# Will this change to a Trainium2 kernel pass its check?

The kernel runs 3 model parts in a row (vith, stable3, phimoe) on the 8 cores of one Trainium2 chip. It is written with Tile and Bass and kept as a source tree under src/, which a build step joins into one file. The check builds it, runs it in the instruction-level simulator with the race detector on, and compares the outputs with a reference. The source before the change passes.

## The change

~~~diff
--- a/src/common/sections.py
+++ b/src/common/sections.py
@@ -4,12 +4,12 @@
         "qkT P w_o w_up w_down own b_o b_down xo got mix mT h2 h2T x1 all2 h2r hid0 hid1 part0 part1 part2 inbox y0 n1 nT row3 "
         "bcol rows4 angles raw3 w3 tmp3 alln hn w_o3 gates gates_f chosen chosen_b count route pick pick_g back gates_all "
         "chosen_all w_gate0 w_gate1 w_gate1b w_upm cs sn P3a0 P3a1 P3b0 P3b1 part3 qkT3 qk3 v3 mix3 inbox3 mT3 rot turn "
-        "w_dn_b backs0 backs1 "
+        "w_dn_b backs "
     ).split(),
     "second": (
         "eye low lowT sel colf eps st mv rcp y0 row3 rows4 w3 hn w_o3 pick w_gate0 w_gate1 w_gate1b w_upm cs sn P3a0 P3a1 "
-        "P3b0 P3b1 part3 y1 qkT3 qk3 v3 mix3 inbox3 mT3 rot turn w_dn_b w_dn_a h hall y1b hid_rows sg hid4 hxT yx backs0 "
-        "backs1 res inbox4 y2 "
+        "P3b0 P3b1 part3 y1 qkT3 qk3 v3 mix3 inbox3 mT3 rot turn w_dn_b w_dn_a h hall y1b hid_rows sg hid4 hxT yx backs "
+        "res inbox4 y2 "
     ).split(),
 }
 def tiles(k, name):
--- a/src/phimoe/finish.py
+++ b/src/phimoe/finish.py
@@ -12,12 +12,12 @@
     s, T, pe, dve = k.s, k.t, k.pe, k.dve
     out = k.pd[d % 2][:, 0, :256]
     if i == 0:
-        pe.wait_ge(s.r_b, 2 * GAIN)
+        pe.wait_ge(s.r_b, GAIN)
         pe.wait_ge(s.r_m, GAIN)
         dve.wait_ge(s.r_res, GAIN)
     pe.wait_ge(s.d_free, max(d - 1, 0))
     for r in range(8):
-        op = pe.matmul(out, (T.backs0, T.backs1)[i][:, r, :], T.inbox4[:, r, :], start=r == 0, stop=r == 7)
+        op = pe.matmul(out, T.backs[:, r, i * 128 : i * 128 + 128], T.inbox4[:, r, :], start=r == 0, stop=r == 7)
     op.then_inc(s.d_full, 1)
     dve.wait_ge(s.d_full, d + 1)
     dve.tensor_tensor(T.y2[:, i], out, T.res[:, i], OP.add).then_inc(s.d_free, 1)
--- a/src/phimoe/plan.py
+++ b/src/phimoe/plan.py
@@ -25,9 +25,8 @@
     "sg": (48128, (128, 448), F32, 8, 8),
     "hid4": (29696, (128, 4, 128), BF, 8, 8),
     "hxT": (25600, (128, 16, 128), BF, 8, 8),
-    "yx": (53504, (128, 2048), BF, 8, 9),
-    "backs0": (50944, (128, 8, 128), BF, 6, 9),
-    "backs1": (162816, (128, 8, 128), BF, 6, 9),
+    "yx": (55040, (128, 2048), BF, 8, 9),
+    "backs": (50944, (128, 8, 256), BF, 6, 9),
     "inbox4": (200576, (128, 8, 256), BF, 8, 9),
     "res": (198528, (128, 2, 256), BF, 7, 9),
     "y2": (199552, (128, 2, 256), BF, 8, 9),
--- a/src/phimoe/route.py
+++ b/src/phimoe/route.py
@@ -50,9 +50,7 @@
     dve.tensor_copy(T.back[:], flipped(k.pd[d % 2])).then_inc(s.d_free, 1)
     return d + 1
 def send(k):
-    T = k.t
-    for i, backs in enumerate((T.backs0, T.backs1)):
-        push(k, backs[:], T.back[:, i * 128 : i * 128 + 128], k.s.r_b, k.s.t_y, repeat="R p n -> S p R n")
+    push(k, k.t.backs[:], k.t.back[:], k.s.r_b, k.s.t_y, repeat="R p n -> S p R n")
 def flipped(slot):
     return slot[:, 0, :128].bitcast(BF)
 def flip_back(k, slot):
--- a/src/schedule.py
+++ b/src/schedule.py
@@ -8,7 +8,7 @@
 def settle(k):
     s, pool = k.s, k.pool
     vith_sends = (s.t_mix, 2), (s.t_h2, 3), (s.t_n, 2), (s.t_p0, 2), (s.t_p1, 2), (s.t_p2, 2)
-    other_sends = (s.t_q0, 4), (s.t_q1, 4), (s.t_h, 1), (s.t_m, 1), (s.t_y, 9), (s.t_cr, 3), (s.hello, 1)
+    other_sends = (s.t_q0, 4), (s.t_q1, 4), (s.t_h, 1), (s.t_m, 1), (s.t_y, 8), (s.t_cr, 3), (s.hello, 1)
     for sem, n in vith_sends + other_sends:
         pool.wait_ge(sem, SENT * n)
 def store(k, out, src):
--- a/src/stable3/plan.py
+++ b/src/stable3/plan.py
@@ -11,7 +11,7 @@
     "alln": (190336, (128, 2, 8, 10, 32), BF, 4, 6),
     "hn": (200576, (128, 10, 512), BF, 4, 7),
     "w_o3": (16384, (128, 3, 2560), BF, 5, 7),
-    "P3a0": (53504, (128, 2, 384), BF, 5, 7),
+    "P3a0": (162816, (128, 2, 384), BF, 5, 7),
     "P3a1": (55040, (128, 2, 384), BF, 5, 7),
     "P3b0": (56576, (128, 2, 512), BF, 5, 7),
     "P3b1": (186496, (128, 2, 512), BF, 6, 7),
--- a/src/vith/plan.py
+++ b/src/vith/plan.py
@@ -14,7 +14,7 @@
     "P": (16384, (128, 2, 6, 768), BF, 1, 1),
     "w_o": (75776, (128, 10, 1280), BF, 0, 2),
     "w_up": (139776, (128, 10, 640), BF, 0, 4),
-    "w_down": (152576, (128, 5, 1280), BF, 0, 5),
+    "w_down": (152576, (128, 5, 1280), BF, 0, 4),
     "own": (165376, (96, 1280), BF, 0, 2),
     "b_o": (205696, (96, 1280), BF, 0, 2),
     "b_down": (208256, (96, 1280), BF, 0, 3),
@@ -27,7 +27,7 @@
     "x1": (178816, (96, 1280), F32, 2, 6),
     "all2": (16384, (128, 3, 8, 10, 2, 16), BF, 2, 4),
     "h2r": (183936, (128, 2, 1280), BF, 2, 3),
-    "hid0": (50944, (128, 5, 256), BF, 3, 5),
+    "hid0": (50944, (128, 5, 256), BF, 3, 4),
     "hid1": (53504, (128, 5, 256), BF, 3, 4),
     "part0": (56064, (128, 1280), BF, 3, 4),
     "part1": (58624, (128, 1280), BF, 3, 6),
~~~

## Review

The diff merges backs0 and backs1 into one tile backs at 50944, moves yx to 55040 and P3a0 to 162816, and shortens w_down and hid0. Starting from the hunk in src/phimoe/plan.py: which tiles of this plan lie in the bytes from 50944 to 59136, and what do the last two numbers of each row say?

~~~text
$ cat -n src/phimoe/plan.py | sed -n '1,60p'
1	from concourse import mybir
2	from src.common.types import BF, F32
3	from src.phimoe.config import PIECES
4	TENSORS = {
5	    "gates": (8352, (128, 2, 2), BF, 0, 8),
6	    "gates_all": (8896, (128, 2, 16), BF, 0, 8),
7	    "chosen_all": (8960, (128, 2, 16), BF, 4, 8),
8	    "gates_f": (11808, (128, 4), F32, 4, 8),
9	    "chosen": (11840, (128, 4), F32, 4, 8),
10	    "chosen_b": (11872, (128, 4), BF, 4, 8),
11	    "count": (11904, (128, 1), mybir.dt.int32, 4, 8),
12	    "route": (11936, (128, 72), F32, 4, 8),
13	    "pick": (12224, (128, 2, 128), BF, 4, 8),
14	    "pick_g": (12736, (128, 2, 128), BF, 4, 8),
15	    "back": (13248, (128, 256), BF, 4, 8),
16	    "w_gate0": (75776, (128, 16, 448), BF, 3, 8),
17	    "w_gate1": (90112, (128, 12, 448), BF, 3, 8),
18	    "w_gate1b": (100864, (128, 4, 448), BF, 4, 8),
19	    "w_upm": (104448, (128, 2, 16, 448), BF, 4, 8),
20	    "w_dn_b": (62720, (128, 3, 2048), BF, 7, 8),
21	    "w_dn_a": (31744, (128, 4, 2048), BF, 8, 8),
22	    "h": (58624, (64, 2048), BF, 7, 7),
23	    "hall": (190336, (128, 2, 2048), BF, 7, 8),
24	    "hid_rows": (4768, (128, 512), BF, 8, 8),
25	    "sg": (48128, (128, 448), F32, 8, 8),
26	    "hid4": (29696, (128, 4, 128), BF, 8, 8),
27	    "hxT": (25600, (128, 16, 128), BF, 8, 8),
28	    "yx": (53504, (128, 2048), BF, 8, 9),
29	    "backs0": (50944, (128, 8, 128), BF, 6, 9),
30	    "backs1": (162816, (128, 8, 128), BF, 6, 9),
31	    "inbox4": (200576, (128, 8, 256), BF, 8, 9),
32	    "res": (198528, (128, 2, 256), BF, 7, 9),
33	    "y2": (199552, (128, 2, 256), BF, 8, 9),
34	    "part4": (133120, (128, 2, 2048), BF, 8, 9),
35	    "yx2": (141312, (128, 2048), BF, 8, 9),
36	    "extra": (145408, (128, 2048), BF, 8, 9),
37	    "back2": (149504, (128, 256), BF, 8, 9),
38	}
39	EARLY = ["g_p", "b_p", "gates", "gates_all"]
40	FIRST = [f"gate0{i}" for i in range(PIECES)] + [f"gate1{i}" for i in range(PIECES - 2)]
41	MIDDLE = [f"gate1{i}" for i in range(PIECES - 2, PIECES)] + [f"up{x}{i}" for i in range(2) for x in range(2)]
42	MIDDLE_B = [f"up{x}{i}" for i in range(2, PIECES) for x in range(2)]
43	LATE_B = [f"dn1{j}" for j in range(3)]
44	LATE_A = [f"dn0{j}{h}" for j in range(3) for h in range(2)] + ["dn03", "dn13"]
~~~

The printed rows put yx (src/phimoe/plan.py:28) at 8 to 9 and h (line 22) at 58624, stage 7 to 7; moved yx covers 55040 to 59136 (2048 BF columns, 4096 bytes), so it now overlaps h by 512 bytes. Those lines do not explain the last two numbers. Starting from src/common/sections.py in the diff: how does tiles() use the two names lists and the stage numbers?

~~~text
$ cat -n src/common/sections.py | sed -n '1,50p'
1	TILES = {
2	    "first": (
3	        "eye low lowT one_row sel cols colf eps st mv rcp upper one_all zero b_qkv row_qkv bcol_a hT xn w_raw w_qkv xs qk v "
4	        "qkT P w_o w_up w_down own b_o b_down xo got mix mT h2 h2T x1 all2 h2r hid0 hid1 part0 part1 part2 inbox y0 n1 nT row3 "
5	        "bcol rows4 angles raw3 w3 tmp3 alln hn w_o3 gates gates_f chosen chosen_b count route pick pick_g back gates_all "
6	        "chosen_all w_gate0 w_gate1 w_gate1b w_upm cs sn P3a0 P3a1 P3b0 P3b1 part3 qkT3 qk3 v3 mix3 inbox3 mT3 rot turn "
7	        "w_dn_b backs0 backs1 "
8	    ).split(),
9	    "second": (
10	        "eye low lowT sel colf eps st mv rcp y0 row3 rows4 w3 hn w_o3 pick w_gate0 w_gate1 w_gate1b w_upm cs sn P3a0 P3a1 "
11	        "P3b0 P3b1 part3 y1 qkT3 qk3 v3 mix3 inbox3 mT3 rot turn w_dn_b w_dn_a h hall y1b hid_rows sg hid4 hxT yx backs0 "
12	        "backs1 res inbox4 y2 "
13	    ).split(),
14	}
15	def tiles(k, name):
16	    return [getattr(k.t, n)[:] for n in TILES[name]] + [p[:] for p in k.pa + k.pd]
17	def marked(k, name):
18	    k.pe.sem_inc(k.s.mark, 1)
19	    return {(k.s.mark, 1): tiles(k, name)}
20	def finished(k, name, a, d):
21	    return {use: tiles(k, name) for use in ((k.s.a_full, a), (k.s.a_free, a), (k.s.d_full, d), (k.s.d_free, d))}
~~~

tiles() turns names into access patterns for the maps that marked() and finished() return; it places no memory, and the meaning of the stage numbers is still open. Starting from the diff's tile names: which lines of src name h, yx, backs, P3a0, w_down, hid0 as tiles, and where are the TENSORS rows placed?

~~~text
$ grep -rnE 'T\.(h|yx|backs[01]?|w_down|hid0)\b|t\.(h|yx|w_down|hid0)\b|P3a0|TENSORS|w_down|hid0|\.backs' src
src/main.py:10:    spec |= {"vith_w_down": rows, "stable3_w_o": rows}
src/stable3/plan.py:2:TENSORS = {
src/stable3/plan.py:14:    "P3a0": (53504, (128, 2, 384), BF, 5, 7),
src/stable3/attend.py:9:    return ((T.P3a0, T.P3a1), (T.P3b0, T.P3b1))[i % 2][b]
src/common/arena.py:2:from src.common.consts import TENSORS as CONSTS
src/common/arena.py:3:from src.phimoe.plan import TENSORS as PHIMOE
src/common/arena.py:4:from src.stable3.plan import TENSORS as STABLE3
src/common/arena.py:5:from src.vith.plan import TENSORS as VITH
src/common/sections.py:4:        "qkT P w_o w_up w_down own b_o b_down xo got mix mT h2 h2T x1 all2 h2r hid0 hid1 part0 part1 part2 inbox y0 n1 nT row3 "
src/common/sections.py:6:        "chosen_all w_gate0 w_gate1 w_gate1b w_upm cs sn P3a0 P3a1 P3b0 P3b1 part3 qkT3 qk3 v3 mix3 inbox3 mT3 rot turn "
src/common/sections.py:10:        "eye low lowT sel colf eps st mv rcp y0 row3 rows4 w3 hn w_o3 pick w_gate0 w_gate1 w_gate1b w_upm cs sn P3a0 P3a1 "
src/common/consts.py:3:TENSORS = {
src/vith/mlp.py:8:    return (k.t.hid0, k.t.hid1)[g % 2]
src/vith/mlp.py:32:    pe.wait_ge(s.ld[N["w_down"] % 16], 16 * (N["w_down"] // 16 + 1))
src/vith/mlp.py:44:                op = pe.matmul(ps[:, h, :320], hidden(k, g)[:, f, i * 128 : i * 128 + 128], T.w_down[:, f, lo : lo + 320], start=f == 0, stop=f == HID - 1)
src/vith/plan.py:2:TENSORS = {
src/vith/plan.py:17:    "w_down": (152576, (128, 5, 1280), BF, 0, 5),
src/vith/plan.py:30:    "hid0": (50944, (128, 5, 256), BF, 3, 5),
src/vith/plan.py:43:THIRD = ["w_up", "w_down"]
src/vith/load.py:50:    load(k, "w_down", k.t.w_down[:], k.ins["vith_w_down"].rearrange("(p j) n -> p j n", p=128))
src/phimoe/experts.py:110:        (eng.copy if eng is k.act else eng.tensor_copy)(k.t.yx[:, c * 512 : c * 512 + 512], slot[:, 0, :]).then_inc(free, 1)
src/phimoe/norm.py:12:    norm.center(k, n, k.t.y1[ROWS, :2048], ROWS, k.t.h[ROWS, :])
src/phimoe/norm.py:14:    push(k, k.t.hall[:], k.t.h[ROWS, :], k.s.r_h, k.s.t_h, repeat="R (i p) n -> S (R p) i n", sizes={"i": 2})
src/phimoe/route.py:54:    for i, backs in enumerate((T.backs0, T.backs1)):
src/phimoe/plan.py:4:TENSORS = {
src/phimoe/finish.py:10:    push(k, k.t.inbox4[:], k.t.yx[:], k.s.r_m, k.s.t_m, rearrange="R p (S n) -> S p R n", sizes={"S": 8})
src/phimoe/finish.py:20:        op = pe.matmul(out, (T.backs0, T.backs1)[i][:, r, :], T.inbox4[:, r, :], start=r == 0, stop=r == 7)
src/phimoe/load.py:39:    t, w = k.t, k.ins["phimoe_w_down"]
src/phimoe/load.py:46:    t, w = k.t, k.ins["phimoe_w_down"]
~~~

The grep gives the readers of w_down and hid0 at src/vith/mlp.py:44, the yx writer at src/phimoe/experts.py:110, and the h users at src/phimoe/norm.py:12 and 14; the TENSORS rows are imported in src/common/arena.py:2-5. From that import: what does the arena do with the offset and the two stage numbers, and does it reject overlaps?

~~~text
$ cat -n src/common/arena.py | sed -n '1,60p'
1	from concourse import mybir
2	from src.common.consts import TENSORS as CONSTS
3	from src.phimoe.plan import TENSORS as PHIMOE
4	from src.stable3.plan import TENSORS as STABLE3
5	from src.vith.plan import TENSORS as VITH
6	BASE, END = 16640, 229344
7	TABLE = {**CONSTS, **VITH, **STABLE3, **PHIMOE}
8	def size(shape, dtype):
9	    n = mybir.dt.size(dtype)
10	    for d in shape[1:]:
11	        n *= d
12	    return n
13	def check_plan():
14	    rows = [(o, o + size(sh, dt), a, b, n) for n, (o, sh, dt, a, b) in TABLE.items()]
15	    for i, (lo, hi, a, b, n) in enumerate(rows):
16	        assert lo % 32 == 0 and BASE + hi <= END, (n, lo, hi)
17	        for lo2, hi2, a2, b2, m in rows[:i]:
18	            assert hi <= lo2 or hi2 <= lo or b < a2 or b2 < a, f"{n} {lo}-{hi} phases {a}-{b} and {m} {lo2}-{hi2} phases {a2}-{b2}"
19	def place(k):
20	    check_plan()
21	    nc = k.nc
22	    k.close.enter_context(nc.sbuf_tensor("arena", [128, END - BASE], mybir.dt.uint8))
23	    k.t = type("Tensors", (), {})()
24	    for name, (offset, shape, dtype, _, _) in TABLE.items():
25	        setattr(k.t, name, nc.alloc_sbuf_tensor_at(name, list(shape), dtype, offset=BASE + offset))
26	    k.pa, k.pd = ([nc.alloc_psum_tensor(f"{r}{i}", [128, 2, 512], mybir.dt.float32) for i in range(2)] for r in ("pa", "pd"))
27	def deep(k, a):
28	    return (k.pa[0], k.pd[0], k.pa[1], k.pd[1])[a % 4], max(a - 3, 0)
~~~

From src/phimoe/norm.py:12 and 14 named in the grep result: which send semaphore does the push that sends h carry, and does anything near it wait for that send to have read the tile?

~~~text
$ cat -n src/phimoe/norm.py | sed -n '1,50p'
1	from src.common import norm
2	from src.common.exchange import SENT, push
3	from src.phimoe.config import ROWS
4	def root(k, n, after_a):
5	    for c in range(4):
6	        k.dve.wait_ge(k.s.a_free, after_a[c // 2])
7	        last = norm.part(k, n, k.t.y1[ROWS, :2048], ROWS, 2048, [c])
8	    norm.root(k, n, ROWS, last)
9	def send(k, n):
10	    for sem in (k.s.t_p1, k.s.t_p2):
11	        k.dve.wait_ge(sem, 2 * SENT)
12	    norm.center(k, n, k.t.y1[ROWS, :2048], ROWS, k.t.h[ROWS, :])
13	    k.pool.wait_ge(k.s.n_xn, n + 1)
14	    push(k, k.t.hall[:], k.t.h[ROWS, :], k.s.r_h, k.s.t_h, repeat="R (i p) n -> S (R p) i n", sizes={"i": 2})
~~~

src/common/arena.py:13-18 checks alignment and bounds and refuses two rows only where both their bytes and their declared stages overlap, so yx (8 to 9) over h (7 to 7) is accepted, and no runtime wait is added; src/phimoe/norm.py:14 sends h with send semaphore t_h, and its lines show no wait for that send. From src/phimoe/experts.py:110, the yx writer: which engine writes yx, in what order, and is there a wait on t_h ahead of it?

~~~text
$ cat -n src/phimoe/experts.py | sed -n '60,125p'
60	def ring(k, q, a, d):
61	    s = k.s
62	    return ((k.act, s.a_free, s.a_full, a, k.pa[a % 2]), (k.dve, s.d_free, s.d_full, d, k.pd[d % 2]))[q % 2]
63	def gather(k, a, d):
64	    s = k.s
65	    k.pe.wait_ge(s.r_h, GAIN)
66	    for q in range(4):
67	        eng, free, full, n, slot = ring(k, q, a, d)
68	        k.pe.wait_ge(free, max(n - 1, 0))
69	        multiply(k, gather_pieces(k, slot, q)).then_inc(full, 1)
70	        eng.wait_ge(full, n + 1)
71	        gathered(k, eng, slot, q).then_inc(free, 1)
72	        a, d = a + (q % 2 == 0), d + q % 2
73	    return a, d
74	def clear(k):
75	    k.dve.memset(k.t.hid_rows[:, UNITS:], 0.0)
76	    k.dve.memset(k.t.hid4[:64, 3, 64:], 0.0)
77	def gates(k, a, d):
78	    s, T, pe, act, slot = k.s, k.t, k.pe, k.act, k.pa[a % 2]
79	    landed(k, "up17")
80	    for q, (free, n) in enumerate(((s.a_free, a - 1), (s.d_free, d - 1), (s.a_free, a), (s.d_free, d))):
81	        pe.wait_ge(free, n)
82	        op = multiply(k, unit_pieces(k, slot, "gate", range(4 * q, 4 * q + 4)))
83	    op.then_inc(s.a_full, 1)
84	    act.wait_ge(s.a_full, a + 1)
85	    act.activation(T.sg[:], slot[:, 0, :UNITS], FN.Silu).then_inc(s.a_free, 1)
86	    return a + 1
87	def hidden(k, d, after_a):
88	    s, T, pe, dve = k.s, k.t, k.pe, k.dve
89	    pe.wait_ge(s.d_free, max(d - 1, 0))
90	    multiply(k, unit_pieces(k, k.pd[d % 2], "up")).then_inc(s.d_full, 1)
91	    dve.wait_ge(s.a_free, after_a)
92	    dve.wait_ge(s.d_full, d + 1)
93	    dve.tensor_tensor(T.hid_rows[:, :UNITS], T.sg[:], k.pd[d % 2][:, 0, :UNITS], OP.mult).then_inc(s.d_free, 1)
94	    return d + 1
95	def units(k, d):
96	    s = k.s
97	    k.pe.wait_ge(s.d_free, d)
98	    flip_units(k, k.pd[d % 2]).then_inc(s.d_full, 1)
99	    k.dve.wait_ge(s.d_full, d + 1)
100	    flipped_units(k, k.dve.tensor_copy, k.pd[d % 2]).then_inc(s.d_free, 1)
101	    return d + 1
102	def down(k, a, d):
103	    landed(k, "dn13")
104	    k.pe.wait_ge(k.s.d_free, d)
105	    for c in range(4):
106	        eng, free, full, n, slot = ring(k, c + 1, a, d)
107	        k.pe.wait_ge(free, max(n - 1, 0))
108	        multiply(k, down_pieces(k, slot, c)).then_inc(full, 1)
109	        eng.wait_ge(full, n + 1)
110	        (eng.copy if eng is k.act else eng.tensor_copy)(k.t.yx[:, c * 512 : c * 512 + 512], slot[:, 0, :]).then_inc(free, 1)
111	        a, d = a + c % 2, d + (c % 2 == 0)
112	    return a, d
~~~

src/phimoe/norm.py:14 shows t_h and r_h on the send. From those names and the other semaphores of the diff: which lines of src wait on or increment t_h, r_h, r_b, t_y, r_m, t_m, t_q0, t_q1, t_p0, t_p1 and r_res?

~~~text
$ grep -rnE '\b(t_h|r_h|r_b|t_y|r_m|t_m|t_q0|t_q1|t_p0|t_p1|r_res)\b|GAIN =|SENT =' src
src/stable3/order.py:60:        k.act.wait_ge(k.s.t_p0, 2 * SENT)
src/stable3/finish.py:23:    push(k, dst, k.t.y1[32:64, :], k.s.r_y10, k.s.t_y, repeat="R (i p) n -> S i R p n", sizes={"i": 2})
src/stable3/finish.py:27:    push(k, dst, k.t.y1b[64:96, :], k.s.r_y11, k.s.t_y, repeat="R (i p) n -> S i R p n", sizes={"i": 2})
src/stable3/out_proj.py:18:    ps, sent = ps[n % 2], (s.t_q0, s.t_q1)[i % 2]
src/stable3/out_proj.py:45:    scatter_tile(k, T.inbox3[:, i % 2, cols], T.part3[:, i % 2, cols], (s.r_in2, s.r_in3)[h], (s.t_q0, s.t_q1)[i % 2])
src/schedule.py:10:    vith_sends = (s.t_mix, 2), (s.t_h2, 3), (s.t_n, 2), (s.t_p0, 2), (s.t_p1, 2), (s.t_p2, 2)
src/schedule.py:11:    other_sends = (s.t_q0, 4), (s.t_q1, 4), (s.t_h, 1), (s.t_m, 1), (s.t_y, 9), (s.t_cr, 3), (s.hello, 1)
src/schedule.py:37:        k.sp.wait_ge(s.t_q1, 4 * SENT)
src/common/exchange.py:2:GAIN = 16
src/common/exchange.py:3:PAIR_GAIN = 32
src/common/exchange.py:4:SENT = 16
src/common/sems.py:15:    "r_in0", "r_in1", "r_in2", "r_in3", "r_m",
src/common/sems.py:16:    "r_n1", "r_n2", "r_h", "r_b", "r_res",
src/common/sems.py:18:    "t_mix", "t_h2", "t_n", "t_h", "t_y", "t_cr",
src/common/sems.py:19:    "t_p0", "t_p1", "t_p2", "t_q0", "t_q1", "t_m",
src/vith/mlp.py:10:    return ((k.t.part0[:], k.s.t_p0), (k.t.part1[:], k.s.t_p1), (k.t.part2[:], k.s.t_p2))[m % 3]
src/vith/finish.py:21:    push(k, dst, src, (k.s.r_y00, k.s.r_y01)[u > 0], k.s.t_y, repeat="R (i p) n -> S i R p n", sizes={"i": 2 * groups})
src/phimoe/experts.py:65:    k.pe.wait_ge(s.r_h, GAIN)
src/phimoe/norm.py:10:    for sem in (k.s.t_p1, k.s.t_p2):
src/phimoe/norm.py:14:    push(k, k.t.hall[:], k.t.h[ROWS, :], k.s.r_h, k.s.t_h, repeat="R (i p) n -> S (R p) i n", sizes={"i": 2})
src/phimoe/route.py:55:        push(k, backs[:], T.back[:, i * 128 : i * 128 + 128], k.s.r_b, k.s.t_y, repeat="R p n -> S p R n")
src/phimoe/finish.py:6:    push(k, k.t.res[:], k.t.y1[ROWS, :2048], k.s.r_res, k.s.t_y, rearrange="R (i p) (S n) -> S (R p) i n", sizes={"i": 2, "S": 8})
src/phimoe/finish.py:10:    push(k, k.t.inbox4[:], k.t.yx[:], k.s.r_m, k.s.t_m, rearrange="R p (S n) -> S p R n", sizes={"S": 8})
src/phimoe/finish.py:15:        pe.wait_ge(s.r_b, 2 * GAIN)
src/phimoe/finish.py:16:        pe.wait_ge(s.r_m, GAIN)
src/phimoe/finish.py:17:        dve.wait_ge(s.r_res, GAIN)
src/phimoe/finish.py:28:    push(k, dst, k.t.y2[:, i], (k.s.r_y20, k.s.r_y21)[i], k.s.t_y, repeat="R p n -> S p R n")
src/phimoe/load.py:40:    for sem in (k.s.t_p1, k.s.t_p2, k.s.t_q1):
~~~

The grep answered that in src t_h appears in src/phimoe/norm.py:14, the settle list of src/schedule.py:11 and the name list; ring() makes chunk 3 of down an act copy, waiting only for PE. The wait on the core's own r_h (experts.py:65) is one order that remains. From push in src/common/exchange.py: what does it issue, and do its lines show what its receive count proves?

~~~text
$ cat -n src/common/exchange.py | sed -n '1,60p'
1	from src.common.types import ALL
2	GAIN = 16
3	PAIR_GAIN = 32
4	SENT = 16
5	def hello(k):
6	    k.pool.remote_sem_update_broadcast(k.s.hello, k.s.t_cr, bir_kernel_barrier=ALL)
7	def push(k, dst, src, recv, sent, **pattern):
8	    k.pool.remote_dma_broadcast_einops(dst, src, recv, sent, **pattern)
9	def scatter_tile(k, inbox, part, recv, sent):
10	    push(k, inbox, part, recv, sent, rearrange="R (S p) n -> S (R p) n")
11	def credit(k, sem):
12	    k.pool.remote_sem_update_broadcast(sem, k.s.t_cr)
~~~

From src/schedule.py:37, where sp waits for t_q1: in which order do the vith, stable3 and phimoe parts run, and does a t_h wait stand before settle?

~~~text
$ cat -n src/schedule.py | sed -n '1,80p'
1	from src.common.exchange import PAIR_GAIN, SENT
2	from src.common.sections import finished, marked
3	from src.common.types import BF
4	from src.phimoe import further
5	from src.phimoe import order as phimoe
6	from src.stable3 import order as stable3
7	from src.vith import order as vith
8	def settle(k):
9	    s, pool = k.s, k.pool
10	    vith_sends = (s.t_mix, 2), (s.t_h2, 3), (s.t_n, 2), (s.t_p0, 2), (s.t_p1, 2), (s.t_p2, 2)
11	    other_sends = (s.t_q0, 4), (s.t_q1, 4), (s.t_h, 1), (s.t_m, 1), (s.t_y, 9), (s.t_cr, 3), (s.hello, 1)
12	    for sem, n in vith_sends + other_sends:
13	        pool.wait_ge(sem, SENT * n)
14	def store(k, out, src):
15	    k.nc.sync.dma_start(out=out, in_=src, cond=k.pid == 0)
16	def store_rows(k, out, rows, c):
17	    store(k, *(x.rearrange("(a b c) n -> b a (c n)", b=16, c=c) for x in (out, rows[:, :])))
18	def run(k):
19	    tc, nc, s, outs = k.tc, k.nc, k.s, k.outs
20	    y0 = nc.dram_tensor("y0_all", [768, 1280], BF, addr_space="Shared")
21	    y1 = [nc.dram_tensor(f"y1_{g}", [256, 2560], BF, addr_space="Shared") for g in range(2)]
22	    y2 = [nc.dram_tensor(f"y2_{i}", [128, 2048], BF, addr_space="Shared") for i in range(2)]
23	    done = {(s.r_y00, PAIR_GAIN): [y0[:, :]], (s.r_y01, PAIR_GAIN): [y0[:, :]]}
24	    with tc.tile_critical(name="first", done=done):
25	        a, d = vith.front(k)
26	        a, d = vith.attention(k, a, d)
27	        a, d = vith.owner(k, a, d)
28	        a, d = vith.mlp_groups(k, a, d)
29	        a, d = stable3.first(k, a, d, y0)
30	        done |= marked(k, "first")
31	    store_rows(k, outs[0], y0, 4)
32	    tc.no_sync_barrier()
33	    done = {(s.r_y10, PAIR_GAIN): [y1[0][:, :]], (s.r_y11, PAIR_GAIN): [y1[1][:, :]]}
34	    done |= {(s.r_y20, PAIR_GAIN): [y2[0][:, :]], (s.r_y21, PAIR_GAIN): [y2[1][:, :]]}
35	    with tc.tile_critical(name="second", done=done):
36	        a, d = stable3.second(k, a, d, y1[0])
37	        k.sp.wait_ge(s.t_q1, 4 * SENT)
38	        a, d = phimoe.first_pass(k, a, d, y1[1])
39	        a, d = phimoe.output(k, a, d, y2)
40	        settle(k)
41	        done |= finished(k, "second", a, d)
42	    for g in range(2):
43	        store_rows(k, outs[1][256 * g : 256 * g + 256, :], y1[g], 2)
44	    for i in range(2):
45	        store_rows(k, outs[2][128 * i : 128 * i + 128, :], y2[i], 2)
46	    (count,) = nc.values_load_multi_w_load_instructions(
47	        k.t.count[0:1, 0:1], min_val=0, max_val=256, skip_runtime_bounds_check_because="a count of 256 tokens", bass_reorder=False
48	    )[1]
49	    further.passes(k, count, y2, outs[2])
50	    k.close.close()
~~~

push is one pool broadcast, whose lines do not show what receive counts prove; no t_h wait stands in schedule.run before settle. Still open: h under yx, P3a0 over w_down, backs over hid1 and old P3a0 bytes, and the t_y count of 8. From phimoe.first_pass and output at src/schedule.py:38-39: where do the pushes of h, back and yx stand, and what precedes the act copy of down?

~~~text
$ cat -n src/phimoe/order.py | sed -n '1,80p'
1	from src.common import warm
2	from src.phimoe import experts, finish
3	from src.stable3 import finish as stable3_finish
4	def first_pass(k, a, d, y1b):
5	    experts.clear(k)
6	    a, d = experts.gather(k, a, d)
7	    a = experts.gates(k, a, d)
8	    d = experts.hidden(k, d, a)
9	    warm.keep_d(k, d, some(k), 3)
10	    d = experts.units(k, d)
11	    for h in range(2):
12	        a = stable3_finish.fold_rows(k, 1, h, a)
13	    stable3_finish.send_second(k, y1b, a)
14	    a, d = experts.down(k, a, d)
15	    finish.send_experts(k, a, d)
16	    return a, d
17	def some(k):
18	    return k.t.w_upm[:, 0].rearrange("p b n -> p (b n)")[:, :512]
19	def output(k, a, d, y2):
20	    warm.keep_d(k, d, some(k), 23)
21	    for i in range(2):
22	        d = finish.combine(k, i, d)
23	        finish.send_output(k, i, d, y2)
24	    return a, d
~~~

In first_pass, gather, gates, hidden, units, fold_rows and send_second come before down, with no t_h wait in src/phimoe/order.py; the push of h and of back do not appear there. Starting from the moved offsets in the diff: which plan rows share bytes with backs (50944 to 55040), yx (55040 to 59136) and P3a0 (162816 to 164352), and could check_plan refuse the new table?

~~~text
$ grep -rnE '"\w+": \((16384|[3-6][0-9]{4}|1[3-6][0-9]{4}), ' src
src/stable3/plan.py:9:    "w3": (31744, (128, 10, 3, 320), BF, 2, 7),
src/stable3/plan.py:13:    "w_o3": (16384, (128, 3, 2560), BF, 5, 7),
src/stable3/plan.py:14:    "P3a0": (53504, (128, 2, 384), BF, 5, 7),
src/stable3/plan.py:15:    "P3a1": (55040, (128, 2, 384), BF, 5, 7),
src/stable3/plan.py:16:    "P3b0": (56576, (128, 2, 512), BF, 5, 7),
src/stable3/plan.py:18:    "qkT3": (133120, (128, 8, 512), BF, 5, 7),
src/stable3/plan.py:19:    "qk3": (141312, (128, 4, 8, 128), BF, 5, 7),
src/stable3/plan.py:20:    "v3": (149504, (128, 4, 4, 81), BF, 5, 7),
src/stable3/plan.py:21:    "part3": (152576, (128, 2, 2560), BF, 6, 7),
src/stable3/plan.py:25:    "inbox3": (165376, (128, 2, 2560), BF, 5, 9),
src/vith/plan.py:6:    "hT": (16384, (128, 10, 768), BF, 0, 0),
src/vith/plan.py:7:    "xn": (31744, (128, 2, 1280), BF, 0, 0),
src/vith/plan.py:8:    "w_raw": (44544, (128, 3, 10, 160), BF, 0, 0),
src/vith/plan.py:9:    "w_qkv": (54144, (128, 3, 10, 160), BF, 0, 0),
src/vith/plan.py:11:    "qk": (36864, (128, 6, 4, 128), BF, 0, 1),
src/vith/plan.py:12:    "v": (63744, (128, 6, 2, 81), BF, 0, 1),
src/vith/plan.py:13:    "qkT": (65696, (128, 4, 768), BF, 0, 1),
src/vith/plan.py:14:    "P": (16384, (128, 2, 6, 768), BF, 1, 1),
src/vith/plan.py:16:    "w_up": (139776, (128, 10, 640), BF, 0, 4),
src/vith/plan.py:17:    "w_down": (152576, (128, 5, 1280), BF, 0, 5),
src/vith/plan.py:18:    "own": (165376, (96, 1280), BF, 0, 2),
src/vith/plan.py:22:    "got": (167936, (96, 8, 160), BF, 1, 2),
src/vith/plan.py:28:    "all2": (16384, (128, 3, 8, 10, 2, 16), BF, 2, 4),
src/vith/plan.py:30:    "hid0": (50944, (128, 5, 256), BF, 3, 5),
src/vith/plan.py:31:    "hid1": (53504, (128, 5, 256), BF, 3, 4),
src/vith/plan.py:32:    "part0": (56064, (128, 1280), BF, 3, 4),
src/vith/plan.py:33:    "part1": (58624, (128, 1280), BF, 3, 6),
src/vith/plan.py:34:    "part2": (61184, (128, 1280), BF, 3, 6),
src/vith/plan.py:35:    "inbox": (64256, (128, 2, 2, 1280), BF, 3, 6),
src/phimoe/plan.py:20:    "w_dn_b": (62720, (128, 3, 2048), BF, 7, 8),
src/phimoe/plan.py:21:    "w_dn_a": (31744, (128, 4, 2048), BF, 8, 8),
src/phimoe/plan.py:22:    "h": (58624, (64, 2048), BF, 7, 7),
src/phimoe/plan.py:25:    "sg": (48128, (128, 448), F32, 8, 8),
src/phimoe/plan.py:28:    "yx": (53504, (128, 2048), BF, 8, 9),
src/phimoe/plan.py:29:    "backs0": (50944, (128, 8, 128), BF, 6, 9),
src/phimoe/plan.py:30:    "backs1": (162816, (128, 8, 128), BF, 6, 9),
src/phimoe/plan.py:34:    "part4": (133120, (128, 2, 2048), BF, 8, 9),
src/phimoe/plan.py:35:    "yx2": (141312, (128, 2048), BF, 8, 9),
src/phimoe/plan.py:36:    "extra": (145408, (128, 2048), BF, 8, 9),
src/phimoe/plan.py:37:    "back2": (149504, (128, 256), BF, 8, 9),
~~~

From stable3.first and stable3.second in src/schedule.py:29 and 36: where do the pushes of back and h stand in src/stable3/order.py?

~~~text
$ cat -n src/stable3/order.py | sed -n '25,104p'
25	def pair(k, t, a, d, **extra):
26	    u = t + 1
27	    def also(place, a, d):
28	        return extra[place](a, d) if place in extra else (a, d)
29	    a = qkv.project(k, "qk", t, a)
30	    rows = a
31	    a = qkv.project(k, "v", t, a)
32	    qkv.rotate(k, t, rows)
33	    d = also("v", a, d)[1]
34	    qkv.project(k, "qk", u, a + 1, range(5))
35	    cols = qkv.columns(k, t, a)
36	    if t == 0:
37	        warm.table(k, FN.Exp)
38	    a = rows = qkv.project(k, "qk", u, a + 1, range(5, 10))
39	    a, d = also("qk", a, d)
40	    d = scored = scores(k, t, a, d, cols)
41	    a, d = also("scores", a, d)
42	    qkv.project(k, "v", u, a, range(6))
43	    qkv.rotate(k, u, rows)
44	    d = lifted = attend.lift_tile(k, t, d, scored)
45	    a = qkv.project(k, "v", u, a, range(6, 10))
46	    if t == 2:
47	        phimoe_load.late(k, a)
48	    a = weighed = weights(k, t, a, lifted)
49	    a = cols = qkv.columns(k, u, a)
50	    a, d = also("weights", a, d)
51	    d = mixed = attend.values(k, t, d, weighed)
52	    a, d = also("values", a, d)
53	    d = attend.row_max(k, u, 0, d, cols)
54	    a = flipped = out_proj.flip_mix(k, t, a, mixed)
55	    d = scored = attend.row_max(k, u, 1, d, cols)
56	    a, d = also("mix", a, d)
57	    a, d = chunk(k, t, 0, a, d, flipped)
58	    d = lifted = attend.lift_tile(k, u, d, scored)
59	    if t == 0:
60	        k.act.wait_ge(k.s.t_p0, 2 * SENT)
61	    a, d = chunk(k, t, 1, a, d, flipped)
62	    a = weighed = weights(k, u, a, lifted)
63	    a, d = chunk(k, t, 2, a, d, flipped)
64	    d = mixed = attend.values(k, u, d, weighed)
65	    a, d = chunk(k, t, 3, a, d, flipped)
66	    a = flipped = out_proj.flip_mix(k, u, a, mixed)
67	    a, d = also("last", a, d)
68	    for c in range(4):
69	        a, d = chunk(k, u, c, a, d, flipped)
70	        if t == 0 and c == 0:
71	            qkv.order_tokens(k, 1)
72	    return a, d
73	def first(k, a, d, y0):
74	    def second_rows(a, d):
75	        d = vith_order.fold(k, 1, d)
76	        vith_finish.norm_group(k, 8, 1, d)
77	        return a, d
78	    def second_columns(a, d):
79	        return a, vith_finish.flip_group(k, 8, 1, d)
80	    def third_rows(a, d):
81	        return a, vith_order.fold(k, 2, d)
82	    a, d = pair(k, 0, a, d, v=second_rows, values=second_columns, last=third_rows)
83	    phimoe_load.late_b(k, d)
84	    k.pool.wait_ge(k.s.d_free, d)
85	    for u, n in ((1, 2), (0, 1)):
86	        vith_finish.send_rows(k, y0, u, n)
87	    route.send(k)
88	    return a, d
89	def second(k, a, d, y1):
90	    rows = []
91	    def fold(a, d):
92	        a = finish.fold_rows(k, 0, len(rows), a)
93	        rows.append(a)
94	        if len(rows) == 2:
95	            finish.give_credit(k, a)
96	            phimoe_finish.send_input(k, a)
97	        return a, d
98	    def norm(a, d):
99	        phimoe_norm.root(k, 9, rows)
100	        return a, d
101	    def send(a, d):
102	        phimoe_norm.send(k, 9)
103	        return a, d
104	    a, d = pair(k, 2, a, d, qk=fold, scores=fold, weights=norm, values=send)
~~~

The printed plan rows show no declared-stage overlap: part3 ends at 152576 + 10240 = 162816, where P3a0 begins, and P3a1 begins at 55040, where backs ends. The order lines show h pushed in the values step of pair 2, and no t_h wait before settle. The library's ordering of two broadcasts on the pool queue was not read. Does the check report the act copy to yx against the read of h?

## Verdict

1. The change joins backs0 and backs1 at 50944 to 55040, moves yx to 55040 to 59136 and P3a0 to 162816 to 164352, and shortens w_down and hid0 to stage 4. arena.py:13-18 compares declared stages, not waits; the printed rows satisfy it.
2. backs over hid1: route.send follows the fold of group 2 in stable3.first (order.py:80-87), likely after each sender's last MLP product. The fold's wait was not read; weighed as small.
3. P3a0 over w_down: mlp_groups precedes stable3.first on PE (schedule.py:28-29); the P3a0 writer was not read, so this is likely safe, not closed.
4. Counts: one push in place of two gives r_b one GAIN; t_y falls from 9 to 8, matching the removed push.
5. Weightiest: h occupies 58624 to 62720. Old yx ended at 53504 + 4096 = 57600, below h. New yx ends at 59136, so chunk 3 (58112 to 59136) covers 512 bytes of h. norm.py:14 sends h to all cores with t_h. experts.py:106-110 gives chunk 3 to act, waiting for PE only; gather's r_h proves arrivals here, not that the outgoing reads ended. The grep shows t_h waited for in settle, after the copies. schedule.py:37 waits for the later t_q1 sends on sp, which does not name h; whether queue order covers it was not read and stays open.
6. The overwrite of h by act is most likely unordered with the send's read: data race.

Forecast: data race.

## The check

~~~text
tile_stack_vith_stable3_phimoe.py: 45 modules, 1782 lines
E   concourse.bass_interp.WorkerRaceCondition: Worker process crashed during simulation: 1 (exit code 1), 2 (exit code 1), 3 (exit code 1), 6 (exit code 1), 7 (exit code 1), 8 (exit code 1)
E   Worker 1 raised bass_rust.RaceCondition: Single-core race (core 0)
E   WRITE(timed_kernel/yx_194) without proper synchronization with prior op READ(timed_kernel/h_188) that updates t_h to 16, but this WRITE only waited on t_h >= 0. The prior op reads the source of core 0's remote-DMA group 24: 8 of 8 directions arrived; core 0 semaphore 134: arrival value 2, this WRITE is ordered after 16; core 4 semaphore 134: arrival value 14, this WRITE is ordered after 0; core 5 semaphore 134: arrival value 14, this WRITE is ordered after 0; core 7 semaphore 134: arrival value 14, this WRITE is ordered after 0; core 1 semaphore 134: arrival value 14, this WRITE is ordered after 0; core 2 semaphore 134: arrival value 14, this WRITE is ordered after 0; core 6 semaphore 134: arrival value 14, this WRITE is ordered after 0; core 3 semaphore 134: arrival value 14, this WRITE is ordered after 0 (semaphore values counted in increments since the start of the program).
E   Prior Instruction I-2821 :  PL RemoteDMABroadcastHostgenTriggerAnt wait:S[n_xn]>=10 out=[dt.bfloat16@timed_kernel/hall_189_set:[[4096, 128], [1, 4096]]] in=[dt.bfloat16@timed_kernel/h_188_set+65536:[[2048, 32], [1, 2048]]] contiguous_bytes=4096 remote_sem=134 remote_sem_name=r_h local_sem_update=SyncUpdate(sync_type='semaphore', id=146, ant_name='t_h', update_mode='sem-add-imm', update_value=16, update_reg=None) src_stride_d=0 src_stride_i=4194304 src_stride_j=262144 dst_stride_s=4194304 dst_stride_i=4096 dst_stride_j=262144 dim_i=2 dim_j=16 dst_shared=False cce=0 cce_dtype=0 replica_group_size=8 port_peer_only=False  layer=timed_kernel
E   Current Instruction I-3262 : ACT TensorCopy wait:S[a_full]>=104 out=[dt.bfloat16@timed_kernel/yx_194_set+1536:[[2048, 128], [1, 512]]] in=[dt.float32@pa1_set:[[1024, 128], [1, 512]]]  update:S[a_free]++1 layer=timed_kernel
E   Prior READ AP: PhysicalAccessPattern(ap=[[2048, 16], [32768, 2], [1, 2048]], offset=65536, dtype=dt.bfloat16, dynamic_ap_info=None, memref='timed_kernel/h_188', memsetref='timed_kernel/h_188_set', shape_register=None, bass_ap=None)
E   Current WRITE AP: PhysicalAccessPattern(ap=[[2048, 128], [1, 512]], offset=1536, dtype=dt.bfloat16, dynamic_ap_info=None, memref='timed_kernel/yx_194', memsetref='timed_kernel/yx_194_set', shape_register=None, bass_ap=None)
E   Shadow view of prior READ:1744
E   Shadow view of current WRITE:2051
E   Prior Instruction Traceback:
E     File "test_sim_stack_vith_stable3_phimoe.py", line 1161, in test_tile_stack_vith_stable3_phimoe
E       _rtest()
E     File "test_sim_stack_vith_stable3_phimoe.py", line 867, in test_tile_stack_vith_stable3_phimoe
E       _ret = tile_stack_vith_stable3_phimoe_kernel(tc, ins, outs)
E     File "src/main.py:13, in tile_stack_vith_stable3_phimoe_kernel
E       schedule__run(common_kernel__open_kernel(tc, ins, outs))
E     File "src/schedule.py:36, in schedule__run
E       a, d = stable3_order__second(k, a, d, y1[0])
E     File "src/stable3/order.py:104, in stable3_order__second
E       a, d = stable3_order__pair(k, 2, a, d, qk=fold, scores=fold, weights=norm, values=send)
E     File "src/stable3/order.py:52, in stable3_order__pair
E       a, d = also("values", a, d)
E     File "src/stable3/order.py:28, in also
E       return extra[place](a, d) if place in extra else (a, d)
E     File "src/stable3/order.py:102, in send
E       phimoe_norm__send(k, 9)
E     File "src/phimoe/norm.py:14, in phimoe_norm__send
E       common_exchange__push(k, k.t.hall[:], k.t.h[phimoe_config__ROWS, :], k.s.r_h, k.s.t_h, repeat="R (i p) n -> S (R p) i n", sizes={"i": 2})
E     File "src/common/exchange.py:8, in common_exchange__push
E       k.pool.remote_dma_broadcast_einops(dst, src, recv, sent, **pattern)
E     File "concourse/bass.py", line 830, in remote_dma_broadcast_einops
E   Current Instruction Traceback:
E     File "test_sim_stack_vith_stable3_phimoe.py", line 1161, in test_tile_stack_vith_stable3_phimoe
E       _rtest()
E     File "test_sim_stack_vith_stable3_phimoe.py", line 867, in test_tile_stack_vith_stable3_phimoe
E       _ret = tile_stack_vith_stable3_phimoe_kernel(tc, ins, outs)
E     File "src/main.py:13, in tile_stack_vith_stable3_phimoe_kernel
E       schedule__run(common_kernel__open_kernel(tc, ins, outs))
E     File "src/schedule.py:38, in schedule__run
...
E     File "src/phimoe/experts.py:110, in phimoe_experts__down
E       (eng.copy if eng is k.act else eng.tensor_copy)(k.t.yx[:, c * 512 : c * 512 + 512], slot[:, 0, :]).then_inc(free, 1)
E   caused by RuntimeError: in instruction I-3262: OpDebugInfo(OpDebugInfoData { op_name: None, tensorizer_id: None, filename: Some("tile_stack_vith_stable3_phimoe.py"), lineno: Some(457), bass_funcname: Some("phimoe_experts__down"), kernel_name: Some("test_tile_stack_vith_stable3_phimoe:timed_kernel"), 
E   (The other workers' errors are in this exception's `raised`, and on stderr.)
1 failed
~~~

## Finding the cause

The result answered yes: the race detector names the act TensorCopy to yx of src/phimoe/experts.py:110, at offset 1536, against the read of h by the push of src/phimoe/norm.py:14, with t_h waited at 0. Does one act wait for t_h at 16, placed ahead of down in src/phimoe/order.py, let the changed kernel pass?

The broadcast of src/phimoe/norm.py:14 that reads h adds 16 to t_h. The diff line that moves yx from 53504 to 55040 in src/phimoe/plan.py puts chunk 3 at 55040 + 3072 = 58112 to 59136, over h from 58624. Chunks 0 to 2 end at 58112, below h. The arrival on core 0 orders the copy after that direction alone; the other seven directions are ordered after 0. Before down nothing on act waits for t_h; settle does so on pool later. The cure is an act wait for SENT on t_h before down.

~~~diff
--- a/src/phimoe/order.py
+++ b/src/phimoe/order.py
@@ -1,4 +1,5 @@
 from src.common import warm
+from src.common.exchange import SENT
 from src.phimoe import experts, finish
 from src.stable3 import finish as stable3_finish
 def first_pass(k, a, d, y1b):
@@ -11,6 +12,7 @@
     for h in range(2):
         a = stable3_finish.fold_rows(k, 1, h, a)
     stable3_finish.send_second(k, y1b, a)
+    k.act.wait_ge(k.s.t_h, SENT)
     a, d = experts.down(k, a, d)
     finish.send_experts(k, a, d)
     return a, d
~~~

The reported race between yx and h should disappear, since one push alone adds 16 to t_h. The kernel likely passes; the remaining risk is another pair of accesses over P3a0, backs or part1 that the first race hid.

~~~text
tile_stack_vith_stable3_phimoe.py: 45 modules, 1784 lines
Relative error of output 0 in the simulator: 3.503e-03
Relative error of output 1 in the simulator: 5.013e-03
Relative error of output 2 in the simulator: 6.033e-03
1 passed
~~~

The fix was run again with one part left out at a time (lines of the changed kernel):
- src/phimoe/order.py:2: needed; without it: E   NameError: name 'SENT' is not defined
- src/phimoe/order.py:14: needed; without it: E   concourse.bass_interp.WorkerRaceCondition: Worker process crashed during simulation: 1 (exit code 1), 2 (exit code 1), 3 (exit code 1), 4 (exit code 1), 5 (exit code 1), 6 (exit code 1), 8 (exit c

## Why

Moving yx to 55040 in src/phimoe/plan.py puts chunk 3 of down at 58112 to 59136, over h, which starts at 58624. The push in src/phimoe/norm.py:14 reads h and adds 16 to t_h. The run on the change raised RaceCondition for the act copy in src/phimoe/experts.py:110 against that read: the copy had waited for t_h at 0 and was ordered after the arrival on core 0 alone, not after the other seven. With act waiting for SENT on t_h before down the kernel passed; with that wait left out it failed with a WorkerRaceCondition. In these runs, disjoint declared stages did not order the overwrite of h after the push's read; the source before the change kept yx clear of h's bytes, and the version that passed waited for t_h.

Read before the verdict: src/phimoe/plan.py:1-60, src/common/sections.py:1-50, src/common/arena.py:1-60, src/phimoe/norm.py:1-50, src/phimoe/experts.py:60-125, src/common/exchange.py:1-60, src/schedule.py:1-80, src/phimoe/order.py:1-80, src/stable3/order.py:25-104.
